# Will this change to a Trainium2 kernel pass its check?

The kernel runs 3 model parts in a row (sdxl, openelm, qwen317) on the 8 cores of one Trainium2 chip. It is written with Tile and Bass and kept as a source tree under src/, which a build step joins into one file. The check builds it, runs it in the instruction-level simulator with the race detector on, and compares the outputs with a reference. The source before the change passes.

## The change

~~~diff
--- a/src/common/consts.py
+++ b/src/common/consts.py
@@ -11,19 +11,22 @@
     return out.reshape(P, 4 * P)
 def copy(k, out, in_, engine=None):
     return lambda: (engine or k.nc.sync).dma_start(out=out, in_=in_)
-def early(k):
+def early(k, eps):
     nc = k.nc
-    k.ident, k.minus_half, k.zeros, k.ones = (k.tile(n) for n in ("ident", "minus_half", "zeros", "ones"))
+    k.ident, k.minus_half, k.zeros, k.ones, k.ones32, k.eps_row = (k.tile(n) for n in ("ident", "minus_half", "zeros", "ones", "ones32", "eps_row"))
     make_identity(nc, k.ident[:])
     nc.gpsimd.memset(k.minus_half[:], -0.5)
     nc.gpsimd.memset(k.zeros[:], 0.0)
     nc.gpsimd.memset(k.ones[0:1, :], 1.0)
+    nc.gpsimd.memset(k.ones32[0:1, :], 1.0)
+    nc.gpsimd.memset(k.eps_row[0:1, 0:1], 0.0)
+    nc.gpsimd.memset(k.eps_row[0:1, 1:2], eps)
     view = lambda t: t[0:64, 0:64].rearrange("p (h q r) -> p h q r", h=2, r=2)
     nc.gpsimd.tensor_copy(k.tile("regroup")[0:64, :].rearrange("p (h r q) -> p h q r", h=2, r=2), view(k.ident))
 def late(k):
     nc = k.nc
     sums, k.spread = k.tile("group_sums"), k.tile("spread")
-    table = nc.inline_tensor(np.stack([same_row(64), same_row(32)], axis=1).reshape(P, 2 * P), name="group_sums_table")
+    table = nc.inline_tensor(np.stack([same_row(64) / 2, same_row(32)], axis=1).reshape(P, 2 * P), name="group_sums_table")
     k.sums = {64: sums[:, 0, :], 32: sums[:, 1, :]}
     moves = nc.inline_tensor(spread(), name="spread_table")
     flat = lambda t: t[:].rearrange("p g q -> p (g q)")
--- a/src/common/norms.py
+++ b/src/common/norms.py
@@ -6,17 +6,20 @@
 def rstd_of(k, out, var, eps):
     k.nc.gpsimd.tensor_scalar_add(out, var, eps)
     k.nc.gpsimd.tensor_tensor(out=out, in0=out, in1=k.minus_half[:], op=ALU.pow)
-def layer_norm_pair(k, out, x, eps, tag, meanwhile=None):
+def layer_norm_pair(k, outs, xs, eps, tag, early=None, meanwhile=None):
     nc, s = k.nc, k.tile(f"{tag}_small")
-    raw, mv, avg, d, rstd = s[:, 0:12].rearrange("p (a b) -> p a b", b=6), s[:, 12:14], s[:, 14:16], s[:, 16:17], s[:, 17:18]
-    stats(nc, mv, [x[:, c, :] for c in range(2)], raw)
+    raw, mv, d, rstd = s[:, 0:12].rearrange("p (a b) -> p a b", b=6), s[:, 12:14], s[:, 16:17], s[:, 17:18]
+    stats(nc, mv, xs, raw)
     ps = k.bank("stat", [128, 2])
-    nc.tensor.matmul(ps[:], k.sums[64], mv, start=True, stop=True)
-    nc.vector.tensor_scalar(out=avg, in0=ps[:], scalar1=0.5, scalar2=None, op0=ALU.mult)
-    nc.vector.tensor_sub(d, mv[:, 0:1], avg[:, 0:1])
-    nc.vector.scalar_tensor_tensor(out=d, in0=d, scalar=d, in1=avg[:, 1:2], op0=ALU.mult, op1=ALU.add)
-    rstd_of(k, rstd, d, eps)
-    nc.vector.tensor_scalar(out=out, in0=x, scalar1=avg[:, 0:1], scalar2=rstd, op0=ALU.subtract, op1=ALU.mult)
+    nc.tensor.matmul(ps[:], k.ones32[0:1, :], k.eps_row[0:1, :], start=True, stop=False)
+    if early:
+        early()
+    nc.tensor.matmul(ps[:], k.sums[64], mv, start=False, stop=True)
+    nc.vector.tensor_sub(d, mv[:, 0:1], ps[:, 0:1])
+    nc.vector.scalar_tensor_tensor(out=d, in0=d, scalar=d, in1=ps[:, 1:2], op0=ALU.mult, op1=ALU.add)
+    nc.gpsimd.tensor_tensor(out=rstd, in0=d, in1=k.minus_half[:], op=ALU.pow)
+    for out, x in zip(outs, xs):
+        nc.vector.tensor_scalar(out=out, in0=x, scalar1=ps[:, 0:1], scalar2=rstd, op0=ALU.subtract, op1=ALU.mult)
     if meanwhile:
         meanwhile()
 def rms_split(k, out, x, eps, width, parts, tag, gain=None, meanwhile=None):
--- a/src/common/rows.py
+++ b/src/common/rows.py
@@ -1,18 +1,21 @@
 from src.common.core import BF16, P
 from src.common.vectors import bias_row
-def pair(ap):
-    return ap.rearrange("p (c n) -> p c n", c=2)
-def project(k, ps, steps, lhs, w, width, bias=None, more=False):
+def halves(ap):
+    n = ap.shape[-1] // 2
+    return [ap[:, 0:n], ap[:, n : 2 * n]]
+def project(k, outs, steps, lhs, w, width, bias=None, more=None, between=None):
     half, steps = width // 2, list(steps)
     if bias:
         row = bias_row(k, bias)
         steps.insert(0, (k.ones[0:1, 0:64], [row[:, j * width : (j + 1) * width] for j in range(2)]))
-    for i, n in enumerate(steps):
-        left, right = n if bias and i == 0 else (lhs(n), [w(n, j) for j in range(2)])
-        for c in range(2):
+    for c, ps in enumerate(outs):
+        if c and between:
+            between()
+        for i, n in enumerate(steps):
+            left, right = n if bias and i == 0 else (lhs(n), [w(n, j) for j in range(2)])
             for j in range(2):
-                out, rhs = ps[64 * j : 64 * j + 64, c, :], right[j][:, c * half : (c + 1) * half]
-                k.nc.tensor.matmul(out, left, rhs, start=i == 0 and not more == "rest", stop=i == len(steps) - 1 and more != "first")
+                rhs = right[j][:, c * half : (c + 1) * half]
+                k.nc.tensor.matmul(ps[64 * j : 64 * j + 64, :], left, rhs, start=i == 0 and more != "rest", stop=i == len(steps) - 1 and more != "first")
 def turned(k, columns):
     ps = k.bank("tr", [P, len(columns), P], BF16)
     for m, src in enumerate(columns):
--- a/src/schedule.py
+++ b/src/schedule.py
@@ -17,6 +17,7 @@
 from src.qwen317 import load as q_load
 from src.qwen317 import plan as q_plan
 from src.sdxl import ckv, crossattn, ffn, ln1, load, oproj, qkv, selfattn
+from src.sdxl import config as cfg
 from src.sdxl.plan import REGIONS
 LOADS = [
     "s_wk", "s_wv", "s_wq", "s_mem", "s_wckv", *[f"s_wo{g}" for g in range(4)],
@@ -35,7 +36,7 @@
     k.pid, k.pool_pid = k.nc.sync.partition_id(), k.nc.gpsimd.partition_id()
     load.x_tiles(k)
     load.columns(k)
-    consts.early(k)
+    consts.early(k, cfg.EPS)
     qkv.prepare(k)
     k.exchange.open(["s_kv_peer", "s_mix_all", "s_ckv_all"], held=2)
     o_load.halves(k)
@@ -50,7 +51,7 @@
     warm(k, 16)
     ln1.run(k)
     at(k, "s_qkv")
-    k.arena.set_banks(tr=(0, 1), mm=(2, 3, 4, 5), acc=(6, 7), stat=(7,), row=(2, 4), warm=(6,))
+    k.arena.set_banks(tr=(0, 1), mm=(2, 3, 4, 5), acc=(6, 7), stat=(7,), row=(2, 3, 4, 5), wide_row=(2, 4), tr3=(0, 1, 6), warm=(7,))
     qkv.run(k)
     resume(k, "s_attn")
     selfattn.attend(k)
@@ -59,7 +60,7 @@
     x1 = oproj.begin(k)
     o_load.rope(k)
     o_load.mask(k)
-    warm(k, 5)
+    warm(k, 11)
     at(k, "s_oproj")
     oproj.self_out(k, x1)
     k.exchange.open(["s_h3T_all1", "s_h3T_all0", "s_part_all1"], held=2)
--- a/src/sdxl/crossattn.py
+++ b/src/sdxl/crossattn.py
@@ -3,20 +3,19 @@
 from src.common.rows import project, tiles, transposed
 from src.sdxl import ckv
 from src.sdxl import config as cfg
-from src.sdxl.oproj import rows_bank
+from src.sdxl.oproj import ORDER, row_banks
 def queries(k):
-    nc, h2T, qc, ps = k.nc, k.tile("s_h2T"), k.tile("s_qc"), rows_bank(k)
+    nc, h2T, qc, outs = k.nc, k.tile("s_h2T"), k.tile("s_qc"), row_banks(k)
     ckv.flatten(k)
-    steps = [(j, m) for j in range(2) for m in range(5)]
-    project(k, ps, steps, lambda n: h2T[:, n[1], 64 * n[0] : 64 * n[0] + 64], lambda n, j: k.tile(f"s_wcq{n[0]}")[:, n[1], j * cfg.SPLIT : (j + 1) * cfg.SPLIT], cfg.SPLIT)
-    nc.scalar.activation(qc[:, 0:320], ps[:, 0, :], ACT.Copy, scale=cfg.SCALE)
-    nc.vector.tensor_scalar_mul(qc[:, 320:640], ps[:, 1, :], cfg.SCALE)
-    ckv.turn(k, 0)
+    weight = lambda n, j: k.tile(f"s_wcq{n[0]}")[:, n[1], j * cfg.SPLIT : (j + 1) * cfg.SPLIT]
+    project(k, outs, ORDER, lambda n: h2T[:, n[1], 64 * n[0] : 64 * n[0] + 64], weight, cfg.SPLIT, between=lambda: ckv.turn(k, 0))
+    nc.vector.tensor_scalar_mul(qc[:, 0:320], outs[0], cfg.SCALE)
+    nc.vector.tensor_scalar_mul(qc[:, 320:640], outs[1], cfg.SCALE)
+    ckv.turn(k, 1)
     transposed(k, k.tile("s_qcT"), tiles(qc, 5))
-    ckv.turn(k, 1)
 def scores(k, s):
     nc, qcT, kcT, pc, cmax = k.nc, k.tile("s_qcT"), k.tile("s_kcT"), k.tile("s_Pc"), k.tile("s_cmax")
-    view = k.bank("row", [P, 2, 512])[:].rearrange("p a (m q) -> p (a m) q", q=P)
+    view = k.bank("wide_row", [P, 2, 512])[:].rearrange("p a (m q) -> p (a m) q", q=P)
     for m in range(5):
         for j in range(2):
             rows, cols = slice(64 * s, 64 * s + 64), slice(64 * j, 64 * j + 64)
@@ -43,10 +42,11 @@
 def attend(k):
     scores(k, 0)
     scores(k, 1)
-    warm(k, 5)
+    warm(k, 7)
     turn(k, 0)
     turn(k, 1)
     mix(k, 0)
     mix(k, 1)
+    warm(k, 3)
     transposed(k, k.tile("s_mixcT"), tiles(k.tile("s_mixc"), 5))
 
--- a/src/sdxl/ffn.py
+++ b/src/sdxl/ffn.py
@@ -3,7 +3,7 @@
 from src.common.linear import chain
 from src.common.norms import layer_norm_pair
 from src.common.order import warm
-from src.common.rows import tiles, turned
+from src.common.rows import halves, tiles, turned
 from src.common.vectors import bias_row, column
 from src.sdxl import config as cfg
 def prepare(k):
@@ -12,7 +12,7 @@
         k.nc.gpsimd.tensor_copy(out, column(k, name).rearrange("p (j m) -> p m j", m=5))
 def norm_and_gather(k):
     x2, h3 = k.tile("s_x2"), k.tile("s_h3")
-    layer_norm_pair(k, h3[:], x2[:].rearrange("p (c n) -> p c n", c=2), cfg.EPS, "s_ln3", meanwhile=lambda: warm(k, 8))
+    layer_norm_pair(k, halves(h3), halves(x2), cfg.EPS, "s_ln3", lambda: warm(k, 3), lambda: warm(k, 6))
     turn = turned(k, tiles(h3, 5))[:].rearrange("p m (j h r q) -> p (m j) h r q", j=2, h=2, r=2)
     wide, tmp = k.tile("s_gb_m"), k.tile("s_ln3_t")
     view = lambda ap: ap.rearrange("p k (h q) -> p k h q", h=2)
--- a/src/sdxl/oproj.py
+++ b/src/sdxl/oproj.py
@@ -1,42 +1,41 @@
 from src.common.core import BF16, P
+from src.common.norms import layer_norm_pair
 from src.common.order import warm
-from src.common.rows import affine, by_tile, pair, project, tiles, turned
+from src.common.rows import affine, by_tile, halves, project, tiles, turned
 from src.common.vectors import column
-from src.common.norms import layer_norm_pair
 from src.sdxl import config as cfg
-def rows_bank(k):
-    return k.bank("row", [P, 2, 512])[:, :, 0:320]
+def row_banks(k):
+    return [k.bank("row", [P, 320])[:] for _ in range(2)]
 def begin(k):
-    ps, x = rows_bank(k), k.tile("s_xown")
+    outs, x = row_banks(k), k.tile("s_xown")
     own = lambda n, j: x[0:64, j * cfg.SPLIT : (j + 1) * cfg.SPLIT]
-    project(k, ps, [0], lambda n: k.tile("regroup")[0:64, :], own, cfg.SPLIT, bias="sdxl_b_o", more="first")
-    return ps
-def self_out(k, out):
+    project(k, outs, [0], lambda n: k.tile("regroup")[0:64, :], own, cfg.SPLIT, bias="sdxl_b_o", more="first")
+    return outs
+def self_out(k, outs):
     nc, got, mix, x1 = k.nc, k.tile("s_mix_all"), k.tile("s_mixO"), k.tile("s_x1")
-    ps = k.bank("tr", [P, 3, 256], BF16)
     for kt in range(3):
-        rows = 128 if kt < 2 else 64
+        rows, ps = 128 if kt < 2 else 64, k.bank("tr3", [P, 256], BF16)
         for r in range(8):
-            src = got[0:32, r, kt * P : kt * P + rows]
-            nc.tensor.transpose(ps[:rows, kt, 32 * r : 32 * r + 32], src, k.ident[0:32, 0:32])
-        k.copy("vav"[kt], mix[:rows, kt, :], ps[:rows, kt, :])
+            nc.tensor.transpose(ps[:rows, 32 * r : 32 * r + 32], got[0:32, r, kt * P : kt * P + rows], k.ident[0:32, 0:32])
+        k.copy("vav"[kt], mix[:rows, kt, :], ps[:rows, :])
     rows = lambda n: 128 if n[0] < 2 else 64
     lhs = lambda n: mix[: rows(n), n[0], 64 * n[1] : 64 * n[1] + 64]
     weight = lambda n, j: k.tile(f"s_wo{n[1]}")[: rows(n), n[0], j * cfg.SPLIT : (j + 1) * cfg.SPLIT]
-    project(k, out, [(kt, g) for g in range(4) for kt in range(3)], lhs, weight, cfg.SPLIT, more="rest")
+    project(k, outs, [(kt, g) for g in range(4) for kt in range(3)], lhs, weight, cfg.SPLIT, more="rest")
     h2, h2T = k.tile("s_h2"), k.tile("s_h2T")
-    layer_norm_pair(k, pair(h2[:]), out, cfg.EPS, "s_ln2", meanwhile=lambda: warm(k, 8))
-    nc.scalar.copy(pair(x1[:]), out)
+    layer_norm_pair(k, halves(h2), outs, cfg.EPS, "s_ln2", lambda: warm(k, 3), lambda: warm(k, 6))
+    for out, ps in zip(halves(x1), outs):
+        nc.scalar.copy(out, ps)
     view, tmp = (lambda t: t[:].rearrange("p m (j i) -> p m j i", j=2)), k.tile("s_ln2_t")
     gain, bias = (by_tile(column(k, f"sdxl_{n}_c"), 5, 64) for n in "gb")
-    for lo, hi in ((0, 3), (3, 5)):
+    for lo, hi in ((0, 2), (2, 5)):
         ps, part = turned(k, tiles(h2, 5)[lo:hi]), slice(lo, hi)
         affine(k, view(h2T)[:, part], view(ps), gain[:, part], bias[:, part], view(tmp)[:, part])
 def cross_out(k):
-    mT = k.tile("s_mixcT")
-    steps = [(j, m) for j in range(2) for m in range(5)]
-    out = rows_bank(k)
+    mT, outs = k.tile("s_mixcT"), row_banks(k)
     weight = lambda n, j: k.tile(f"s_wco{n[0]}")[:, n[1], j * cfg.SPLIT : (j + 1) * cfg.SPLIT]
-    project(k, out, steps, lambda n: mT[:, n[1], 64 * n[0] : 64 * n[0] + 64], weight, cfg.SPLIT, bias="sdxl_b_co")
-    k.nc.vector.tensor_add(pair(k.tile("s_x2")[:]), out, pair(k.tile("s_x1")[:]))
+    project(k, outs, ORDER, lambda n: mT[:, n[1], 64 * n[0] : 64 * n[0] + 64], weight, cfg.SPLIT, bias="sdxl_b_co")
+    for out, ps, x in zip(halves(k.tile("s_x2")), outs, halves(k.tile("s_x1"))):
+        k.nc.vector.tensor_add(out, ps, x)
+ORDER = [(j, m) for m in range(5) for j in range(2)]
 
--- a/src/sdxl/plan.py
+++ b/src/sdxl/plan.py
@@ -8,6 +8,8 @@
     region("zeros", [512], BF16, "start", "end"),
     region("minus_half", [1], F32, "start", "end"),
     region("ones", [128], BF16, "start", "q_in"),
+    region("ones32", [128], F32, "start", "s_ln3"),
+    region("eps_row", [2], F32, "start", "s_ln3"),
     region("regroup", [64], BF16, "start", "s_oproj"),
     region("vector_rows", [128], BF16, "start", "s_ckv"),
     region("vectors", [66], F32, "s_attn", "q_in"),
~~~

## Review

The change moves row accumulators from one two-bank tile to separate banks, redefines bank groups in src/schedule.py, and adds two constant regions. How does src/schedule.py order the phases and set the bank groups?

~~~text
$ cat -n src/schedule.py | sed -n '1,80p'
1	from src.common import consts, vectors
2	from src.common.arena import Arena
3	from src.common.core import Core
4	from src.common.exchange import Exchange
5	from src.common.mlp import run
6	from src.common.order import Filler, warm
7	from src.common.stages import AT
8	from src.common.stream import Stream
9	from src.openelm import attn as o_attn
10	from src.openelm import ffn as o_ffn
11	from src.openelm import inputs as o_inputs
12	from src.openelm import load as o_load
13	from src.openelm import plan as o_plan
14	from src.openelm import qkv as o_qkv
15	from src.qwen317 import ffn as q_ffn
16	from src.qwen317 import inputs as q_inputs
17	from src.qwen317 import load as q_load
18	from src.qwen317 import plan as q_plan
19	from src.sdxl import ckv, crossattn, ffn, ln1, load, oproj, qkv, selfattn
20	from src.sdxl.plan import REGIONS
21	LOADS = [
22	    "s_wk", "s_wv", "s_wq", "s_mem", "s_wckv", *[f"s_wo{g}" for g in range(4)],
23	    *[f"s_w{n}{j}" for n in ("cq", "co", "gate", "up") for j in range(2)], "s_wdown",
24	    "o_wq0", "o_wq1", "o_wkv", "o_wo0", "o_wo1", *[f"o_w{n}{c}" for n in ("gate", "up", "down") for c in range(2)],
25	    *[f"q_w{n}{j}" for n in ("gate", "up") for j in range(6)], "q_wdown0", "q_wdown1",
26	]
27	LAST = ["s_y_all0", "o_y_all0", "o_y_all1", "q_y_all"]
28	def at(k, stage):
29	    k.arena.now = AT[stage]
30	    k.stream.pump()
31	def resume(k, stage):
32	    k.stream.gate(k.exchange.sent)
33	    at(k, stage)
34	def sdxl(k):
35	    k.pid, k.pool_pid = k.nc.sync.partition_id(), k.nc.gpsimd.partition_id()
36	    load.x_tiles(k)
37	    load.columns(k)
38	    consts.early(k)
39	    qkv.prepare(k)
40	    k.exchange.open(["s_kv_peer", "s_mix_all", "s_ckv_all"], held=2)
41	    o_load.halves(k)
42	    small = vectors.load(k) + load.own_rows(k) + consts.late(k) + q_load.row_weights(k)
43	    k.later = o_load.rope_inputs(k) + o_load.mask_inputs(k) + o_load.gains(k)
44	    k.nc.gpsimd.tensor_copy(k.tile("s_cols32")[:], k.tile("s_cols")[:])
45	    k.stream.pump(until="s_wq")
46	    k.stream.small = small
47	    k.arena.set_banks(tr=(0, 1, 6, 7), warm=(5,))
48	    at(k, "s_ln1")
49	    k.stream.flush()
50	    warm(k, 16)
51	    ln1.run(k)
52	    at(k, "s_qkv")
53	    k.arena.set_banks(tr=(0, 1), mm=(2, 3, 4, 5), acc=(6, 7), stat=(7,), row=(2, 4), warm=(6,))
54	    qkv.run(k)
55	    resume(k, "s_attn")
56	    selfattn.attend(k)
57	    resume(k, "s_ckv")
58	    ckv.project(k)
59	    x1 = oproj.begin(k)
60	    o_load.rope(k)
61	    o_load.mask(k)
62	    warm(k, 5)
63	    at(k, "s_oproj")
64	    oproj.self_out(k, x1)
65	    k.exchange.open(["s_h3T_all1", "s_h3T_all0", "s_part_all1"], held=2)
66	    at(k, "s_cq")
67	    ffn.prepare(k)
68	    crossattn.queries(k)
69	    at(k, "s_cattn")
70	    crossattn.attend(k)
71	    at(k, "s_co")
72	    oproj.cross_out(k)
73	    at(k, "s_ln3")
74	    ffn.norm_and_gather(k)
75	    resume(k, "s_ffn1")
76	    k.arena.set_banks(tr=(0, 1), mm=(4, 5, 2, 3), wide=(6,), stat=(7,), warm=(7,))
77	    y1 = ffn.begin(k, 1, "wide")
78	    warm(k, 12)
79	    run(ffn.hidden(k, 1, "mm"))
80	    run(ffn.down(k, 1, "mm"))
~~~

The order is begin at line 59, self_out at 64, queries at 68, attend at 70, cross_out at 72 and norm_and_gather at 74, with one bank map from line 53 to line 76. How does src/common/arena.py pick a bank and place a region?

~~~text
$ cat -n src/common/arena.py | sed -n '1,80p'
1	from concourse import mybir
2	from src.common.stages import ORDER
3	SBUF_BYTES = 191 * 1024
4	BANKS = 8
5	BANK_BYTES = 2048
6	SIZES = {mybir.dt.float32: 4, mybir.dt.bfloat16: 2}
7	class Region:
8	    def __init__(self, name, shape, dtype, first, last, offset=None):
9	        self.name, self.shape, self.dtype, self.first, self.last, self.offset = name, shape, dtype, first, last, offset
10	        size = SIZES[dtype]
11	        for n in shape[1:]:
12	            size *= n
13	        self.bytes = -(-size // 32) * 32
14	    def meets(self, other):
15	        return self.first <= other.last and other.first <= self.last
16	def pack(regions, capacity=SBUF_BYTES):
17	    placed = [r for r in regions if r.offset is not None]
18	    for r in sorted(regions, key=lambda r: (r.first - r.last - 1) * r.bytes):
19	        if r.offset is not None:
20	            continue
21	        busy = sorted((o.offset, o.offset + o.bytes) for o in placed if o.meets(r))
22	        at = 0
23	        for lo, hi in busy:
24	            if at + r.bytes <= lo:
25	                break
26	            at = max(at, hi)
27	        assert at + r.bytes <= capacity, f"no room for {r.name} ({r.bytes} bytes, stages {r.first} to {r.last}) at {at}"
28	        r.offset = at
29	        placed.append(r)
30	    return {r.name: r for r in regions}
31	class Arena:
32	    def __init__(self, sbuf, psum, regions):
33	        self.sbuf, self.psum, self.regions, self.now, self.serial = sbuf, psum, pack(regions), 0, 0
34	        self.banks, self.turn = {}, {}
35	    def check(self, name):
36	        r = self.regions[name]
37	        assert r.first <= self.now <= r.last, f"{name} is planned for {ORDER[r.first]} to {ORDER[r.last]}, not {ORDER[self.now]}"
38	    def tile(self, name):
39	        r = self.regions[name]
40	        return self.sbuf.tile(list(r.shape), r.dtype, name=name, offset=r.offset)
41	    def set_banks(self, **groups):
42	        self.banks, self.turn = groups, dict.fromkeys(groups, 0)
43	    def bank(self, group, shape, dtype=mybir.dt.float32):
44	        choice = self.banks[group]
45	        first = choice[self.turn[group] % len(choice)]
46	        self.turn[group] += 1
47	        self.serial += 1
48	        return self.psum.tile(list(shape), dtype, name=f"{group}_{self.serial}", offset=first * BANK_BYTES)
~~~

Lines 43-48 rotate per group and place a tile at bank times 2048, with no memory of other groups; lines 16-29 pack SBUF by lifetime. Candidate hazards: stat bank 7 with warm bank 7, ones32 and eps_row space. This look asks how src/common/order.py allocates the warm bank.

~~~text
$ cat -n src/common/order.py | sed -n '1,70p'
1	from concourse import mybir
2	from src.common.core import P
3	class Filler:
4	    def __init__(self):
5	        self.queue = []
6	    def add(self, work):
7	        self.queue.append(work)
8	    def take(self, units):
9	        while units > 0 and self.queue:
10	            try:
11	                next(self.queue[0])
12	                units -= 1
13	            except StopIteration:
14	                self.queue.pop(0)
15	    def drain(self):
16	        self.take(10**6)
17	def warm(k, count, cols=512):
18	    ps = k.bank("warm", [P, 512])
19	    for _ in range(count):
20	        k.nc.tensor.matmul(ps[:, 0:cols], k.ident[:], k.zeros[:, 0:cols], start=True, stop=True)
21	def after(tc, later, earlier, reason):
22	    info = mybir.DependencyInfo(mybir.DependencyClass.Sync, mybir.DependencyReason.DATA)
23	    tc.add_manual_dep(later, earlier.name, info, reason=reason)
~~~

Line 18 of order.py allocates a new warm tile on each use, and the change sets warm=(7,) beside stat=(7,), so early() would place one between two stat matmuls. Which src lines build the psum and sbuf pools passed to Arena?

~~~text
$ grep -rnE 'Arena\(|pool\(|psum|TileContext|add_manual_dep|after\(' src
src/schedule.py:136:    with tc.sbuf_pool(name="arena", bufs=1) as sbuf, tc.psum_pool(name="banks", bufs=1) as psum, tc.manual_schedule():
src/schedule.py:137:        k.arena = Arena(sbuf, psum, REGIONS + o_plan.REGIONS + q_plan.REGIONS)
src/common/arena.py:32:    def __init__(self, sbuf, psum, regions):
src/common/arena.py:33:        self.sbuf, self.psum, self.regions, self.now, self.serial = sbuf, psum, pack(regions), 0, 0
src/common/arena.py:48:        return self.psum.tile(list(shape), dtype, name=f"{group}_{self.serial}", offset=first * BANK_BYTES)
src/common/stream.py:21:            after(k.tc, section, inst, "the stream pauses for an exchange")
src/common/order.py:21:def after(tc, later, earlier, reason):
src/common/order.py:23:    tc.add_manual_dep(later, earlier.name, info, reason=reason)
~~~

schedule.py line 136 opens both pools with bufs=1 under a manual schedule, and the rule for a new tile over a live one is still unknown. This look asks which docs pages describe tiles placed by an explicit offset, their release and their errors.

~~~text
$ grep -rnE 'offset=|[Oo]verlapping|same bytes|older tile|released|stale|evict' docs
(library or docs, not printed)
~~~

The docs grep pointed to docs/trainium-docs/programming-models/02-tile.md lines 29 to 69 on placed tiles. What does that page say happens when a tile is used after a newer tile on its bytes?

~~~text
$ cat -n docs/trainium-docs/programming-models/02-tile.md | sed -n '26,70p'
(library or docs, not printed)
~~~

Lines 48 to 62 of that page say the first write of a placed tile waits for the last use of tiles written earlier on its bytes. This look asks what order of reads and writes the present layer_norm_pair in src/common/norms.py has before the change.

~~~text
$ cat -n src/common/norms.py | sed -n '1,60p'
1	from src.common.core import ACT, ALU
2	def stats(nc, out, pieces, small):
3	    for i, x in enumerate(pieces):
4	        nc.vector.bn_stats(small[:, i, :], x)
5	    nc.vector.bn_aggr(out, small[:, 0 : len(pieces), :])
6	def rstd_of(k, out, var, eps):
7	    k.nc.gpsimd.tensor_scalar_add(out, var, eps)
8	    k.nc.gpsimd.tensor_tensor(out=out, in0=out, in1=k.minus_half[:], op=ALU.pow)
9	def layer_norm_pair(k, out, x, eps, tag, meanwhile=None):
10	    nc, s = k.nc, k.tile(f"{tag}_small")
11	    raw, mv, avg, d, rstd = s[:, 0:12].rearrange("p (a b) -> p a b", b=6), s[:, 12:14], s[:, 14:16], s[:, 16:17], s[:, 17:18]
12	    stats(nc, mv, [x[:, c, :] for c in range(2)], raw)
13	    ps = k.bank("stat", [128, 2])
14	    nc.tensor.matmul(ps[:], k.sums[64], mv, start=True, stop=True)
15	    nc.vector.tensor_scalar(out=avg, in0=ps[:], scalar1=0.5, scalar2=None, op0=ALU.mult)
16	    nc.vector.tensor_sub(d, mv[:, 0:1], avg[:, 0:1])
17	    nc.vector.scalar_tensor_tensor(out=d, in0=d, scalar=d, in1=avg[:, 1:2], op0=ALU.mult, op1=ALU.add)
18	    rstd_of(k, rstd, d, eps)
19	    nc.vector.tensor_scalar(out=out, in0=x, scalar1=avg[:, 0:1], scalar2=rstd, op0=ALU.subtract, op1=ALU.mult)
20	    if meanwhile:
21	        meanwhile()
22	def rms_split(k, out, x, eps, width, parts, tag, gain=None, meanwhile=None):
23	    nc, s, sq = k.nc, k.tile(f"{tag}_small"), k.tile(f"{tag}_sq")
24	    ps, rstd = k.bank("stat", [128, 1]), s[:, 4:5]
25	    for n, (sums, cols) in enumerate(parts):
26	        nc.scalar.activation(sq[:, cols], x[:, cols], ACT.Square, accum_out=s[:, n : n + 1])
27	    for n, (sums, cols) in enumerate(parts):
28	        nc.tensor.matmul(ps[:], sums, s[:, n : n + 1], start=n == 0, stop=n == len(parts) - 1)
29	    nc.vector.tensor_scalar(out=rstd, in0=ps[:], scalar1=1.0 / width, scalar2=eps, op0=ALU.mult, op1=ALU.add)
30	    nc.gpsimd.tensor_tensor(out=rstd, in0=rstd, in1=k.minus_half[:], op=ALU.pow)
31	    if gain is None:
32	        nc.vector.tensor_scalar_mul(out, x, rstd)
33	    else:
34	        nc.vector.scalar_tensor_tensor(out=out, in0=x, scalar=rstd, in1=gain, op0=ALU.mult, op1=ALU.mult)
35	    if meanwhile:
36	        meanwhile()
~~~

norms.py line 14 is the one stat matmul of layer_norm_pair, and line 15 reads its result with no warm call between. Which docs lines say whether manual_schedule keeps program order per engine?

~~~text
$ grep -rnE 'manual_schedule|Deadlock detected' docs
(library or docs, not printed)
~~~

The norms.py lines showed sums[64] read undivided with a 0.5 factor at line 15, which the change moves into the table. This look asks where the whole of src/ reads k.sums, so that a second reader of the halved table can be found.

~~~text
$ grep -rnE 'sums\b|layer_norm_pair|rstd_of|same_row' src
src/sdxl/plan.py:15:    region("group_sums", [2, 128], F32, "start", "end"),
src/sdxl/ffn.py:4:from src.common.norms import layer_norm_pair
src/sdxl/ffn.py:15:    layer_norm_pair(k, h3[:], x2[:].rearrange("p (c n) -> p c n", c=2), cfg.EPS, "s_ln3", meanwhile=lambda: warm(k, 8))
src/sdxl/ln1.py:2:from src.common.norms import rstd_of, stats
src/sdxl/ln1.py:11:        rstd_of(k, rstd, mv[:, 1:2], cfg.EPS)
src/sdxl/oproj.py:5:from src.common.norms import layer_norm_pair
src/sdxl/oproj.py:28:    layer_norm_pair(k, pair(h2[:]), out, cfg.EPS, "s_ln2", meanwhile=lambda: warm(k, 8))
src/common/consts.py:4:def same_row(period):
src/common/consts.py:25:    sums, k.spread = k.tile("group_sums"), k.tile("spread")
src/common/consts.py:26:    table = nc.inline_tensor(np.stack([same_row(64), same_row(32)], axis=1).reshape(P, 2 * P), name="group_sums_table")
src/common/consts.py:27:    k.sums = {64: sums[:, 0, :], 32: sums[:, 1, :]}
src/common/consts.py:30:    return [copy(k, flat(sums), table[:, :]), copy(k, flat(k.spread), moves[:, :])]
src/common/norms.py:6:def rstd_of(k, out, var, eps):
src/common/norms.py:9:def layer_norm_pair(k, out, x, eps, tag, meanwhile=None):
src/common/norms.py:14:    nc.tensor.matmul(ps[:], k.sums[64], mv, start=True, stop=True)
src/common/norms.py:18:    rstd_of(k, rstd, d, eps)
src/common/norms.py:25:    for n, (sums, cols) in enumerate(parts):
src/common/norms.py:27:    for n, (sums, cols) in enumerate(parts):
src/common/norms.py:28:        nc.tensor.matmul(ps[:], sums, s[:, n : n + 1], start=n == 0, stop=n == len(parts) - 1)
src/openelm/inputs.py:21:    rms_split(k, h[:], ps[:], cfg.EPS, cfg.WIDTH, [(k.sums[32], slice(0, cfg.PIECE))], "o_rms1", k.tile("o_row_g_a")[:], meanwhile=lambda: k.filler.take(2))
src/openelm/attn.py:50:    rms_split(k, h2[:], out[:], cfg.EPS, cfg.WIDTH, [(k.sums[32], slice(0, cfg.PIECE))], "o_rms2", k.tile("o_row_g_m")[:], meanwhile=lambda: k.filler.take(2))
src/openelm/load.py:33:    nc.tensor.matmul(ps[:], k.sums[32][:32, :], cs[:32, :], start=True, stop=True)
~~~

sums[64] is read only at norms.py line 14. The docs grep pointed to 02-tile.md lines 184 to 206: what do they say about written order that cannot run?

~~~text
$ cat -n docs/trainium-docs/programming-models/02-tile.md | sed -n '180,212p'
(library or docs, not printed)
~~~

02-tile.md lines 184-206 say that in a manual_schedule region without engines= each engine issues in written order, and that the compile stops with a deadlock where an instruction waits for a pool slot which nothing but a later instruction of its own engine gives back. How do warm and acc tiles interleave in src/sdxl/selfattn.py, since warm moves to bank 7?

~~~text
$ cat -n src/sdxl/selfattn.py | sed -n '1,70p'
1	from src.common import vectors
2	from src.common.core import ACT, ALU, BF16, P, X
3	from src.common.order import warm
4	from src.sdxl import ckv
5	from src.sdxl import config as cfg
6	from src.sdxl.qkv import keys, values
7	PAIRS = [((0, 0), (0, 1)), ((0, 2), (0, 3)), ((0, 4), (1, 4)), ((1, 0), (1, 1)), ((1, 2), (1, 3))]
8	LAST = {2: 0, 4: 1}
9	def scores(k, n):
10	    nc, banks = k.nc, [k.bank("mm", [P, 512]) for _ in range(2)]
11	    for half, kv in enumerate(("s_kv", "s_kv_peer")):
12	        for s, (par, h) in zip(banks, PAIRS[n]):
13	            m, rows = h // 2, slice(h % 2 * 64, h % 2 * 64 + 64)
14	            q = k.tile("s_QT")[rows, m, par:256:2]
15	            nc.tensor.matmul(s[:, half * 256 : half * 256 + 256], q, keys(k.tile(kv))[rows, m, :], start=True, stop=True)
16	    for i, s in enumerate(banks):
17	        u = 2 * n + i
18	        nmax = k.tile("s_nmax")[:, u : u + 1]
19	        nc.vector.tensor_reduce(out=nmax, in_=s[:], axis=X, op=ALU.max, negate=True)
20	        nc.scalar.activation(k.tile(f"s_P{u % 4}")[:], s[:], ACT.Exp, bias=nmax, scale=1.0)
21	def turn(k, u):
22	    p, pT, ps = k.tile(f"s_P{u % 4}"), k.tile(f"s_PT{u % 4}"), k.bank("tr", [P, 4, P], BF16)
23	    for kt in range(4):
24	        k.nc.tensor.transpose(ps[:, kt, :], p[:, kt * P : (kt + 1) * P], k.ident[:])
25	    k.copy("va"[u % 2], pT[:], ps[:])
26	def mix(k, u, outs):
27	    par, h = PAIRS[u // 2][u % 2]
28	    pT = k.tile(f"s_PT{u % 4}")
29	    for kt in range(4):
30	        V = values(k.tile("s_kv" if kt < 2 else "s_kv_peer"))
31	        k.nc.tensor.matmul(outs[par][:, h, :], pT[:, kt, :], V[:, kt % 2, h, :], start=kt == 0, stop=kt == 3)
32	def finish(k, par, outs):
33	    r = k.tile("s_rec")[:, par * 5 : par * 5 + 5]
34	    out = k.tile("s_mix")[:, par, :].rearrange("p (h e) -> p h e", e=64)
35	    k.nc.vector.reciprocal(r, outs[par][:, :, 64])
36	    k.nc.vector.tensor_mul(out, outs[par][:, :, 0:64], r.unsqueeze(2).to_broadcast([P, 5, 64]))
37	def attend(k):
38	    ckv.prepare(k)
39	    vectors.turn(k)
40	    for load in k.later:
41	        load()
42	    outs = [k.bank("acc", [P, 5, 65]) for _ in range(2)]
43	    for n in range(len(PAIRS) + 2):
44	        if n < len(PAIRS):
45	            scores(k, n)
46	            warm(k, (5, 3, 1, 0, 0)[n])
47	        if 0 <= n - 1 < len(PAIRS):
48	            turn(k, 2 * n - 2)
49	            turn(k, 2 * n - 1)
50	        if n >= 2:
51	            mix(k, 2 * n - 4, outs)
52	            mix(k, 2 * n - 3, outs)
53	            if n - 2 in LAST:
54	                finish(k, LAST[n - 2], outs)
55	    k.exchange.scatter("s_mix_all", k.tile("s_mix")[:], "R (S q) r c -> S (r q) R c", dst=k.tile("s_mix_all")[0:32, :, :], hold=True)
~~~

selfattn.py lines 43-52 write outs[1] of bank 7 first at n=4, after the last nonzero warm at n=2. SBUF packing was not computed to the end and remains open. Does the check stop on the bank 7 cycle?

## Verdict

1. The change splits the stat accumulation of layer_norm_pair into an eps matmul (stop=False), then early(), then the sums[64] matmul. schedule.py line 53 becomes stat=(7,) and warm=(7,); warm was in bank 6.
2. Before, norms.py lines 14-19 wrote and read the stat tile with no warm between; meanwhile ran afterwards, in bank 6.
3. Now early() is warm(k, 3). order.py lines 18-20 allocate a new [P, 512] tile, and arena.py line 48 puts it on bank 7, already written by the eps matmul. 02-tile.md line 48: its first write waits for the stat tile's last use, the final tensor_scalar on Vector. That needs the sums[64] matmul, written after the warm matmuls on the tensor engine. schedule.py line 136 opens manual_schedule without engines, so written order holds (lines 184 and 206). This is a cycle, first at s_ln2, again at s_ln3.
4. Closed: halved sums[64] (read at norms.py line 14); warm over acc in selfattn.py (bank 7 outs[1] first written at n=4, after the last nonzero warm).
5. Open: packing of ones32 and eps_row, not computed in full.
6. The bank 7 cycle weighs most: the build likely refuses with a deadlock.

Forecast: deadlock.

## The check

~~~text
tile_stack_sdxl_openelm_qwen317.py: 36 modules, 1370 lines
E   concourse.bass_interp.DeadlockException: Deadlock detected!
E   Tile warm_61_978 (needed by I-979, InstMatmult from src/common/order.py:20) is waiting for a slot of tag 'offset=14336 bytes=2048 bufs=1 align_bytes=32' of pool 'banks' (bufs=1); all of that tag's slots are held by stat_60_976.
E   If the tiles on a line above must be live at the same time, raise bufs= for their tag or give some of them another tag.
E   If tiles on the same bytes must be live at the same time, give one of them other bytes, for example with offset= or a larger ring window.
Core 0 deadlocked waiting for tile slot warm_61_978 (space=PSUM, bytes=262144, tag=Some("offset=14336 bytes=2048 bufs=1 align_bytes=32_banks_98")) in I-979
(cores stuck: [0]; every core's waits and its program are in check.log)
1 failed
~~~

## Finding the cause

The check showed stat_60_976 holding offset 14336, which is bank 7, while warm_61_978 waits for it from order.py line 20. How does the bank map of the changed src/schedule.py read, and which warm calls stand under it?

~~~text
$ cat -n src/schedule.py | sed -n '46,82p'
46	    k.stream.pump(until="s_wq")
47	    k.stream.small = small
48	    k.arena.set_banks(tr=(0, 1, 6, 7), warm=(5,))
49	    at(k, "s_ln1")
50	    k.stream.flush()
51	    warm(k, 16)
52	    ln1.run(k)
53	    at(k, "s_qkv")
54	    k.arena.set_banks(tr=(0, 1), mm=(2, 3, 4, 5), acc=(6, 7), stat=(7,), row=(2, 3, 4, 5), wide_row=(2, 4), tr3=(0, 1, 6), warm=(7,))
55	    qkv.run(k)
56	    resume(k, "s_attn")
57	    selfattn.attend(k)
58	    resume(k, "s_ckv")
59	    ckv.project(k)
60	    x1 = oproj.begin(k)
61	    o_load.rope(k)
62	    o_load.mask(k)
63	    warm(k, 11)
64	    at(k, "s_oproj")
65	    oproj.self_out(k, x1)
66	    k.exchange.open(["s_h3T_all1", "s_h3T_all0", "s_part_all1"], held=2)
67	    at(k, "s_cq")
68	    ffn.prepare(k)
69	    crossattn.queries(k)
70	    at(k, "s_cattn")
71	    crossattn.attend(k)
72	    at(k, "s_co")
73	    oproj.cross_out(k)
74	    at(k, "s_ln3")
75	    ffn.norm_and_gather(k)
76	    resume(k, "s_ffn1")
77	    k.arena.set_banks(tr=(0, 1), mm=(4, 5, 2, 3), wide=(6,), stat=(7,), warm=(7,))
78	    y1 = ffn.begin(k, 1, "wide")
79	    warm(k, 12)
80	    run(ffn.hidden(k, 1, "mm"))
81	    run(ffn.down(k, 1, "mm"))
82	    ffn.send_parts(k, 1)
~~~

The check named the warm tile and the stat tile that hold each other up. This look asks where the changed layer_norm_pair in src/common/norms.py calls early between the two stat matmuls.

~~~text
$ cat -n src/common/norms.py | sed -n '6,26p'
6	def rstd_of(k, out, var, eps):
7	    k.nc.gpsimd.tensor_scalar_add(out, var, eps)
8	    k.nc.gpsimd.tensor_tensor(out=out, in0=out, in1=k.minus_half[:], op=ALU.pow)
9	def layer_norm_pair(k, outs, xs, eps, tag, early=None, meanwhile=None):
10	    nc, s = k.nc, k.tile(f"{tag}_small")
11	    raw, mv, d, rstd = s[:, 0:12].rearrange("p (a b) -> p a b", b=6), s[:, 12:14], s[:, 16:17], s[:, 17:18]
12	    stats(nc, mv, xs, raw)
13	    ps = k.bank("stat", [128, 2])
14	    nc.tensor.matmul(ps[:], k.ones32[0:1, :], k.eps_row[0:1, :], start=True, stop=False)
15	    if early:
16	        early()
17	    nc.tensor.matmul(ps[:], k.sums[64], mv, start=False, stop=True)
18	    nc.vector.tensor_sub(d, mv[:, 0:1], ps[:, 0:1])
19	    nc.vector.scalar_tensor_tensor(out=d, in0=d, scalar=d, in1=ps[:, 1:2], op0=ALU.mult, op1=ALU.add)
20	    nc.gpsimd.tensor_tensor(out=rstd, in0=d, in1=k.minus_half[:], op=ALU.pow)
21	    for out, x in zip(outs, xs):
22	        nc.vector.tensor_scalar(out=out, in0=x, scalar1=ps[:, 0:1], scalar2=rstd, op0=ALU.subtract, op1=ALU.mult)
23	    if meanwhile:
24	        meanwhile()
25	def rms_split(k, out, x, eps, width, parts, tag, gain=None, meanwhile=None):
26	    nc, s, sq = k.nc, k.tile(f"{tag}_small"), k.tile(f"{tag}_sq")
~~~

The deadlock names offset 14336, which is bank 7, so another bank for warm is considered. This look asks which bank requests and warm calls of src/sdxl in the changed source use acc or tr3, the groups that include bank 6.

~~~text
$ grep -rnE 'bank\(|warm\(' src/sdxl
src/sdxl/selfattn.py:10:    nc, banks = k.nc, [k.bank("mm", [P, 512]) for _ in range(2)]
src/sdxl/selfattn.py:22:    p, pT, ps = k.tile(f"s_P{u % 4}"), k.tile(f"s_PT{u % 4}"), k.bank("tr", [P, 4, P], BF16)
src/sdxl/selfattn.py:42:    outs = [k.bank("acc", [P, 5, 65]) for _ in range(2)]
src/sdxl/selfattn.py:46:            warm(k, (5, 3, 1, 0, 0)[n])
src/sdxl/ckv.py:7:        ps = k.bank("tr", [P, 4, P], BF16)
src/sdxl/ckv.py:14:    ps = k.bank("mm", [P, 2, cfg.CK])
src/sdxl/ckv.py:28:    ps, lo = k.bank("tr", [P, 5, P], BF16), 5 * half
src/sdxl/crossattn.py:18:    view = k.bank("wide_row", [P, 2, 512])[:].rearrange("p a (m q) -> p (a m) q", q=P)
src/sdxl/crossattn.py:28:    nc, pc, pcT, tr = k.nc, k.tile("s_Pc"), k.tile("s_PcT"), k.bank("tr", [P, 5, P], BF16)
src/sdxl/crossattn.py:33:    nc, pcT, V, ps = k.nc, k.tile("s_PcT"), k.tile("s_Vc"), k.bank("acc", [P, 5, 65])
src/sdxl/crossattn.py:45:    warm(k, 7)
src/sdxl/crossattn.py:50:    warm(k, 3)
src/sdxl/ffn.py:15:    layer_norm_pair(k, halves(h3), halves(x2), cfg.EPS, "s_ln3", lambda: warm(k, 3), lambda: warm(k, 6))
src/sdxl/ffn.py:41:    ps, x2, row = k.bank(group, [P, cfg.QUARTER]), k.tile("s_x2"), bias_row(k, "sdxl_b_down")
src/sdxl/qkv.py:16:        ps = k.bank("mm", [P, 256])
src/sdxl/qkv.py:24:        ps = k.bank("mm", [P, cfg.GROUP_COLS])
src/sdxl/ln1.py:17:        ps = k.bank("tr", [P, 256], BF16)
src/sdxl/oproj.py:8:    return [k.bank("row", [P, 320])[:] for _ in range(2)]
src/sdxl/oproj.py:17:        rows, ps = 128 if kt < 2 else 64, k.bank("tr3", [P, 256], BF16)
src/sdxl/oproj.py:26:    layer_norm_pair(k, halves(h2), outs, cfg.EPS, "s_ln2", lambda: warm(k, 3), lambda: warm(k, 6))
~~~

The changed lines show early() at norms.py lines 15-16 between the matmuls of lines 14 and 17, and schedule.py line 54 giving stat and warm bank 7. In src/sdxl, bank 6 has the acc and tr3 tiles beside it. Does the kernel pass when warm returns to bank 6?

The message names warm_61_978, needed by a matmul of src/common/order.py line 20, waiting for offset 14336, held by stat_60_976. With BANK_BYTES 2048 that offset is 7 times 2048, so bank 7. In src/common/norms.py the eps matmul at line 14 writes the stat tile, early() at line 16 allocates and writes a warm tile, and the matmul at line 17 completes the sum. The last readers of the stat tile, at line 22, need line 17. The warm matmuls wait for those readers, yet stand ahead of line 17 on the tensor engine, whose written order is fixed by manual_schedule. The change set this off at src/schedule.py line 54, where warm moved from bank 6 to bank 7, the bank of stat, while early() came in between the two matmuls.

~~~diff
--- a/src/schedule.py
+++ b/src/schedule.py
@@ -51,7 +51,7 @@
     warm(k, 16)
     ln1.run(k)
     at(k, "s_qkv")
-    k.arena.set_banks(tr=(0, 1), mm=(2, 3, 4, 5), acc=(6, 7), stat=(7,), row=(2, 3, 4, 5), wide_row=(2, 4), tr3=(0, 1, 6), warm=(7,))
+    k.arena.set_banks(tr=(0, 1), mm=(2, 3, 4, 5), acc=(6, 7), stat=(7,), row=(2, 3, 4, 5), wide_row=(2, 4), tr3=(0, 1, 6), warm=(6,))
     qkv.run(k)
     resume(k, "s_attn")
     selfattn.attend(k)
~~~

The kernel will likely pass. Warm tiles in bank 6 meet acc and tr3 tiles whose readers do not depend on later tensor engine work: outs[0] in selfattn.py is first written after the last nonzero warm, and the third tr3 tile is copied out by Vector before the norm.

~~~text
tile_stack_sdxl_openelm_qwen317.py: 36 modules, 1370 lines
Relative error of output 0 in the simulator: 4.971e-03
Relative error of output 1 in the simulator: 6.188e-03
Relative error of output 2 in the simulator: 7.301e-03
1 passed
~~~

## Why

In the changed src/common/norms.py, layer_norm_pair writes the stat tile with the eps matmul, calls early(), and then adds the sums[64] matmul. src/schedule.py line 54 had both stat and warm on bank 7. The warm matmul of src/common/order.py line 20 needed the slot held by the stat tile, whose last readers needed the sums[64] matmul, written behind the warm matmuls on the tensor engine. The build stopped with warm_61_978 waiting for the slot held by stat_60_976. Returning warm to bank 6 was the only edit, and that run passed with early() still between the two matmuls.

In these versions, layer_norm_pair failed with a warm tile on the stat tile's bank written between the two matmuls of one sum, and held with no such tile written between the stat tile's first matmul and its last read.

Read before the verdict: src/schedule.py:1-80, src/common/arena.py:1-80, src/common/order.py:1-70, docs/trainium-docs/programming-models/02-tile.md:26-70, src/common/norms.py:1-60, docs/trainium-docs/programming-models/02-tile.md:180-212, src/sdxl/selfattn.py:1-70.
